# Will this change to a Trainium2 kernel pass its check?

The kernel runs 3 model parts in a row (tinystar, lstm, stablelm) on the 8 cores of one Trainium2 chip. It is written with Tile and Bass and kept as a source tree under src/, which a build step joins into one file. The check builds it, runs it in the instruction-level simulator with the race detector on, and compares the outputs with a reference. The source before the change passes.

## The change

~~~diff
--- a/src/common/consts.py
+++ b/src/common/consts.py
@@ -2,7 +2,7 @@
 from src.common.order import Section
 from src.common.types import BF16, F32, P, Act, Alu
 class Consts:
-    def __init__(self, lanes, arena, first):
+    def __init__(self, lanes, arena, first, rows):
         nc = lanes.nc
         region = arena.region("const")
         self.ident = region.take("ident", [P, P], BF16)
@@ -24,10 +24,12 @@
             n = s.dve.mark(nc.vector.memset(self.minus_half[:], -0.5))
             s.act.wait(s.dve, n)
             self.table(s, Act.Exp)
+            for t in rows:
+                s.dve.mark(nc.vector.memset(t[:], 0.0))
             s.dve.wait(s.pool, made)
             s.dve.mark(nc.vector.tensor_copy(self.ident[:], ident32[:]))
             s.done(s.pool, count, ident32)
-            s.done(s.dve, self.ident, self.ones, self.minus_half, ident32)
+            s.done(s.dve, self.ident, self.ones, self.minus_half, ident32, *rows)
     def load_core(self, s):
         return s.load(self.loaded, self.core[:], self.count[:, bass.ds(self.pid, 1)], self.core, self.count)
     def table(self, s, function):
--- a/src/duet.py
+++ b/src/duet.py
@@ -65,13 +65,13 @@
         return (
             (self.second_drive, self.pump(3), self.drive(1, low), self.turn(4)),
             (self.drive(1, high), self.own_inputs, self.columns, self.pump(3), self.drive(2, low), self.turn(2), self.decode.prepare),
-            (self.product(0), self.drive(2, (2,)), self.first_rows, self.pump(2), self.drive(2, (3,)), self.turned_rows(0), self.turn(4)),
+            (self.product(0), self.drive(2, (2,)), self.first_rows, self.drive(2, (3,)), self.turned_rows(0), self.turn(4)),
             (self.pump(3), self.drive(3, low + high), self.turn(2)),
-            (self.own_columns, self.pump(3), self.qkv(0), self.qkv(1), self.rotate),
+            (self.own_columns, self.pump(4), self.qkv(0), self.qkv(1), self.rotate),
             (self.pump(3), self.queries, self.product(1), self.scores(0), self.turned_rows(1), self.rows(0)),
-            (self.pump(3), self.product(2), self.scores(1), self.scores(2), self.rows(1), self.weigh(0), self.weigh(1), self.rows(2), self.spread(0), self.spread(1)),
+            (self.pump(4), self.product(2), self.scores(1), self.scores(2), self.rows(1), self.weigh(0), self.weigh(1), self.rows(2), self.spread(0), self.spread(1)),
             (self.pump(4), self.scores(3), self.rows(3), self.weigh(2), self.weigh(3), self.qkv(2), self.mixed(0), self.mixed(1), self.spread(2),
-             self.taken(0), self.spread(3), self.finished(0), self.mixed(2), self.mixed(3)),
+             self.taken(0), self.finished(0), self.spread(3), self.mixed(2), self.mixed(3)),
         )
     def sends(self):
         ls, sl, gather = self.ls, self.sl, self.exchange.gather
@@ -95,18 +95,18 @@
             else:
                 steps.run(lanes, arena, c, ls, n, self.exchange, pieces, sends)
         with Section(lanes, "mix") as s:
+            self.turned_rows(2)(s)
+            self.product(3)(s)
             self.taken(1)(s)
             self.finished(1)(s)
-            self.turned_rows(2)(s)
         for half in range(2):
             self.exchange.gather(sl.mixall[half][:].rearrange("p r u b -> p r (u b)"), sl.mixt[half][:].rearrange("p u b -> p (u b)"))
-        output.run(lanes, arena, sl, 0)
         with Section(lanes, "rows") as s:
-            self.product(3)(s)
             self.turned_rows(3)(s)
             s.sp.wait(s.act, s.act.n)
         self.exchange.to_first(*(outputs.rows(ls, i) for i in range(2, 4)))
-        output.run(lanes, arena, sl, 1)
+        for half in range(2):
+            output.run(lanes, arena, sl, half)
         outputs.store_tokens()
         for i in range(1, 4):
             outputs.store_rows(i)
--- a/src/schedule.py
+++ b/src/schedule.py
@@ -41,13 +41,13 @@
     stream = Stream(lanes)
     def first(s, c):
         tinystar_load.first(s, ins, c, ts, lanes.dma())
-    c = Consts(lanes, arena, first)
+    c = Consts(lanes, arena, first, (*ts.rows, ls.b_in, sl.bias))
     outputs = Outputs(nc, outs, c.pid)
     stream.add(all_loads(ins, c, ts, ls, sl))
     keys, vectors = Keys(sl), [lanes.dma() for _ in range(2)]
     buffers = [*(t[:] for t in (*ts.kvall, *ts.htx, ts.partx, *ls.xt, *ls.state, sl.x, *sl.mixall, *sl.y2all)), *outputs.buffers()]
     with Exchange(tc, SENDS, buffers) as exchange:
         hand_over = lambda s, ready: lstm_start.turned(s, arena, c, ls, ready)
-        tinystar.run(lanes, arena, c, ts, stream, exchange, ins, vectors, (ls.b_in, sl.bias), ls.y0, hand_over, keys)
+        tinystar.run(lanes, arena, c, ts, stream, exchange, ins, vectors, ls.y0, hand_over, keys)
         Duet(lanes, arena, c, ls, sl, keys, stream, exchange, ins, vectors[0]).run(outputs)
 
--- a/src/tinystar/layers.py
+++ b/src/tinystar/layers.py
@@ -1,7 +1,7 @@
 from src.tinystar import attend, ffn, project, start
 from src.tinystar.config import E, LAYERS
-def run(lanes, arena, c, p, stream, exchange, ins, vectors, rows, y, tail, keys):
-    gap = start.run(lanes, arena, c, p, stream, ins, *vectors, (*p.rows, *rows))
+def run(lanes, arena, c, p, stream, exchange, ins, vectors, y, tail, keys):
+    gap = start.run(lanes, arena, c, p, stream, ins, *vectors)
     for l in range(LAYERS):
         project.run(lanes, arena, c, p, l)
         exchange.gather(p.kvall[l][:], p.kv[:])
--- a/src/tinystar/start.py
+++ b/src/tinystar/start.py
@@ -26,12 +26,10 @@
     s.done(s.dve, gap, p.mask, c.core)
     s.done(s.act, p.maskt, arena.pairs[3])
     s.done(s.pe, arena.pairs[3])
-def run(lanes, arena, c, p, stream, ins, vectors, others, rows):
+def run(lanes, arena, c, p, stream, ins, vectors, others):
     nc = lanes.nc
     gap = arena.region("act", skip=36 * 1024).take("gap", [P, 2 * P], F32)
     gaps(nc, gap)
-    for t in rows:
-        nc.gpsimd.memset(t[:], 0.0)
     with Section(lanes, "start") as s:
         load.first_vectors(s, ins, p, 0, vectors, nc.scalar)
         stream.pump(s, 2)
~~~

## Review

The diff reorders steps in src/duet.py: a pump moves between exchanges, finished(0) now precedes spread(3), and product(3) moves ahead of taken(1). It also moves the zeroing memsets from gpsimd to the vector engine. Which methods do product, turned_rows, taken, finished and pump call?

~~~text
$ cat -n src/duet.py | sed -n '1,80p'
1	from src.common import norm
2	from src.common.order import Section
3	from src.common.types import Act
4	from src.common.warm import warm
5	from src.lstm import cell, project, start, steps
6	from src.stablelm import attend, heads, load, output
7	class Duet:
8	    def __init__(self, lanes, arena, c, ls, sl, keys, stream, exchange, ins, vectors):
9	        self.lanes, self.arena, self.c, self.ls, self.sl, self.stream, self.exchange = lanes, arena, c, ls, sl, stream, exchange
10	        self.keys, self.decode = keys, attend.Decode(lanes.nc, arena, c, sl)
11	        self.own, self.vectors, self.ins = lanes.dma(), vectors, ins
12	    def turn(self, n):
13	        return lambda s: self.keys.turn(s, n)
14	    def pump(self, n):
15	        return lambda s: self.stream.pump(s, n)
16	    def drive(self, i, quarters, step=(0, 1)):
17	        return lambda s: cell.drive(s, self.arena, self.c, self.ls, i, quarters, step)
18	    def second_drive(self, s):
19	        self.drive(0, range(4), (1,))(s)
20	    def columns(self, s):
21	        load.columns(s, self.arena, self.c, self.sl, 4)
22	    def warm(self, n):
23	        def piece(s):
24	            warm(s, self.arena, 5, self.c.ident[:], self.ls.w_back[:, 0, :], n)
25	            s.done(s.pe, self.c.ident)
26	        return piece
27	    def own_inputs(self, s):
28	        project.own_columns(s, self.c, self.ls, s.dve)
29	    def product(self, i):
30	        return lambda s: project.product(s, self.arena, self.c, self.ls, i, 7)
31	    def turned_rows(self, i):
32	        return lambda s: project.turned(s, self.arena, self.c, self.ls, i, 7)
33	    def first_rows(self, s):
34	        project.first_rows(s, self.arena, self.c, self.ls, 6)
35	    def statistics(self, s):
36	        heads.statistics(s, self.sl)
37	    def own_columns(self, s):
38	        load.own_input(s, self.c, self.sl, self.own)
39	    def qkv(self, part):
40	        return lambda s: heads.project(s, self.arena, self.c, self.sl, part)
41	    def rotate(self, s):
42	        heads.rotate(s, self.sl)
43	    def queries(self, s):
44	        heads.spread(s, self.arena, self.c, self.sl, self.decode)
45	    def scores(self, g):
46	        return lambda s: self.decode.scores(s, g)
47	    def rows(self, *groups):
48	        return lambda s: self.decode.rows(s, *groups)
49	    def weigh(self, g):
50	        return lambda s: self.decode.weigh(s, g)
51	    def spread(self, g):
52	        return lambda s: self.decode.spread(s, g)
53	    def mixed(self, g):
54	        return lambda s: self.decode.mix(s, g)
55	    def taken(self, half):
56	        def piece(s):
57	            self.decode.take(s, 2 * half)
58	            self.decode.take(s, 2 * half + 1)
59	            self.decode.new_weights(s, half)
60	        return piece
61	    def finished(self, half):
62	        return lambda s: self.decode.finish(s, half)
63	    def pieces(self):
64	        low, high = (0, 1), (2, 3)
65	        return (
66	            (self.second_drive, self.pump(3), self.drive(1, low), self.turn(4)),
67	            (self.drive(1, high), self.own_inputs, self.columns, self.pump(3), self.drive(2, low), self.turn(2), self.decode.prepare),
68	            (self.product(0), self.drive(2, (2,)), self.first_rows, self.pump(2), self.drive(2, (3,)), self.turned_rows(0), self.turn(4)),
69	            (self.pump(3), self.drive(3, low + high), self.turn(2)),
70	            (self.own_columns, self.pump(3), self.qkv(0), self.qkv(1), self.rotate),
71	            (self.pump(3), self.queries, self.product(1), self.scores(0), self.turned_rows(1), self.rows(0)),
72	            (self.pump(3), self.product(2), self.scores(1), self.scores(2), self.rows(1), self.weigh(0), self.weigh(1), self.rows(2), self.spread(0), self.spread(1)),
73	            (self.pump(4), self.scores(3), self.rows(3), self.weigh(2), self.weigh(3), self.qkv(2), self.mixed(0), self.mixed(1), self.spread(2),
74	             self.taken(0), self.spread(3), self.finished(0), self.mixed(2), self.mixed(3)),
75	        )
76	    def sends(self):
77	        ls, sl, gather = self.ls, self.sl, self.exchange.gather
78	        rows = lambda i: lambda: self.exchange.to_first(self.outputs.rows(ls, i))
79	        tokens, store = lambda: self.outputs.tokens(self.exchange, ls), self.outputs
80	        return ((), (), (lambda: gather(sl.x[:], ls.first[:]),), (), (rows(0),), (), (rows(1), lambda: store.store_rows(0)), (tokens,))
~~~

These lines show product and turned_rows delegate to src/lstm/project.py with 7 as the last argument, and taken, finished and spread go to self.decode; pump totals stay 24 with 3+3+2+3+3+3+3+4 against 3+3+0+3+4+3+4+4. What do project.product, project.turned and project.first_rows write, which arena places do they take, and what do they wait on?

~~~text
$ cat -n src/lstm/project.py | sed -n '1,60p'
1	import concourse.bass as bass
2	from src.common import moves
3	from src.common.types import P, Act
4	from src.lstm.config import AHEAD, FT, KT, PER, SEQS
5	def own_columns(s, c, p, lane):
6	    for i, n in enumerate(AHEAD):
7	        src = p.xt[i][:].rearrange("p r (n f b) -> p n f r b", f=FT, b=PER)[:, :, bass.ds(c.pid % FT, 1)]
8	        out = p.xown[:, i:i + n, :].rearrange("p n (f r b) -> p n f r b", f=1, r=8)
9	        lane.mark((s.lanes.nc.scalar.copy if lane is s.act else s.lanes.nc.vector.tensor_copy)(out, src))
10	    s.done(lane, p.xown, *p.xt)
11	def product(s, arena, c, p, i, bank):
12	    nc = s.lanes.nc
13	    ps = arena.bank(bank)[:, 0:2 * SEQS]
14	    s.claim(s.pe, bank)
15	    for k in range(KT):
16	        nc.tensor.matmul(ps, lhsT=p.w_own[:, k, :], rhs=p.state[i][:, :, k, :], start=k == 0, stop=False)
17	    last = nc.tensor.matmul(ps, lhsT=c.ident[:], rhs=p.xown[:, 2 * i:2 * i + 2, :], start=False, stop=True)
18	    s.act.wait(s.pe, s.pe.mark(last))
19	    s.claim(s.act, "yt read")
20	    for t in range(2):
21	        out, src = p.yt[:, t, :].rearrange("p (b r) -> p r b", r=8), ps[:, t * SEQS:(t + 1) * SEQS].rearrange("p (r b) -> p r b", r=8)
22	        last = nc.scalar.activation(out, src, Act.Identity, bias=p.b_own[:, 0:1])
23	    n = s.act.mark(last)
24	    s.give(bank, s.act)
25	    s.give("yt", s.act, n)
26	    s.done(s.pe, p.w_own, p.state[i], p.xown, c.ident, arena.pairs[bank // 2])
27	    s.done(s.act, p.yt, p.b_own, arena.pairs[bank // 2])
28	def turned(s, arena, c, p, i, bank):
29	    ps = arena.bank16(bank)[0:SEQS, 0:2 * P]
30	    s.claim(s.pe, bank, "yt")
31	    n = moves.turn(s, c, ps, [p.yt[:, t, :] for t in range(2)])
32	    s.give("yt read", s.pe, n)
33	    s.give(bank, s.act, moves.copy_after(s, s.act, p.y1[i][:].rearrange("p t u -> p (t u)"), ps, (s.pe, n)))
34	    s.done(s.pe, p.yt, c.ident, arena.pairs[bank // 2])
35	    s.hand(s.act, p.y1[i])
36	    s.done(s.act, arena.pairs[bank // 2])
37	def first_rows(s, arena, c, p, bank):
38	    ps = arena.bank16(bank)[:, 0:P]
39	    s.claim(s.pe, bank, "yt")
40	    n = moves.turn(s, c, ps, [p.yt[:].rearrange("p t b -> p (t b)")[:, 0:P]])
41	    s.give(bank, s.dve, moves.copy_after(s, s.dve, p.first[:], ps, (s.pe, n)))
42	    s.done(s.pe, p.yt)
43	    s.hand(s.dve, p.first)
~~~

Lines 11-43 of src/lstm/project.py show product claims bank 7 and yt read, writes p.yt and gives yt, while turned and first_rows claim yt. The diff zeroes ls.b_in, sl.bias and ts.rows on the vector engine. Where is rows placed, and which lines write or read rows and yt?

~~~text
$ grep -rnE '\bb_in\b|\bbias\b ?=|sl\.bias|p\.bias|\.rows\b|\byt\b|yt read|minus_half|ident32' src
src/duet.py:48:        return lambda s: self.decode.rows(s, *groups)
src/duet.py:71:            (self.pump(3), self.queries, self.product(1), self.scores(0), self.turned_rows(1), self.rows(0)),
src/duet.py:72:            (self.pump(3), self.product(2), self.scores(1), self.scores(2), self.rows(1), self.weigh(0), self.weigh(1), self.rows(2), self.spread(0), self.spread(1)),
src/duet.py:73:            (self.pump(4), self.scores(3), self.rows(3), self.weigh(2), self.weigh(3), self.qkv(2), self.mixed(0), self.mixed(1), self.spread(2),
src/duet.py:78:        rows = lambda i: lambda: self.exchange.to_first(self.outputs.rows(ls, i))
src/duet.py:108:        self.exchange.to_first(*(outputs.rows(ls, i) for i in range(2, 4)))
src/tinystar/layers.py:4:    gap = start.run(lanes, arena, c, p, stream, ins, *vectors, (*p.rows, *rows))
src/tinystar/project.py:40:            src, bias = out[rows].rearrange("p (m i) -> p m i", i=ROWS), p.vec[l][rows, B_Q + h:B_Q + h + 1]
src/tinystar/project.py:45:                lane.mark(nc.scalar.activation(dst, src, Act.Identity, bias=bias, scale=SCALE))
src/tinystar/plan.py:40:        self.rows = [const.take(f"ts_rows{l}", [P, 2 * D], BF16) for l in range(LAYERS)]
src/tinystar/ffn.py:17:    out, bias = arena.bank(2 + h)[:, 0:part.stop - part.start], p.rows[l][:, row + part.start:row + part.stop]
src/tinystar/ffn.py:56:                                                              bias=p.vec[l][:, B_UP + t:B_UP + t + 1]))
src/tinystar/ffn.py:72:        s.done(s.pe, p.mix, p.rows[l], c.ones, pairs[1], c.ident)
src/tinystar/ffn.py:81:        s.done(s.act, p.vec[l], pairs[3], c.spark, c.minus_half)
src/tinystar/ffn.py:93:        s.done(s.pe, p.ht, p.htx[l], *downs, p.hid, p.rows[l], c.ones, *pairs)
src/tinystar/ffn.py:110:        s.done(s.pe, p.hid, p.partx, p.rows[l], pairs[1], c.ident, c.ones)
src/tinystar/load.py:28:        load(p.rows[l][0:1, h * D:(h + 1) * D], ins["tinystar_" + name][l:l + 1, :])
src/tinystar/load.py:29:    s.done(lane, p.rows[l], p.other16[l])
src/schedule.py:31:    w_back, w_in, h0a, h0b, c0, b_row, b_in, w_own = lstm_load.loads(ins, c, ls)
src/schedule.py:35:    return [*first, *second[:3], w_back, w_in, h0a, h0b, b_in, w_own, *second[3:], c0, b_row, *keys[:12], *w_q, *keys[12:], *w_k,
src/schedule.py:51:        tinystar.run(lanes, arena, c, ts, stream, exchange, ins, vectors, (ls.b_in, sl.bias), ls.y0, hand_over, keys)
src/common/norm.py:15:    lanes.nc.gpsimd.tensor_tensor(p.rstd[:], p.rstd[:], c.minus_half[:], Alu.pow)
src/common/norm.py:26:    return lane.mark(nc.scalar.activation(out, ps, Act.Identity, bias=bias, scale=gain))
src/common/order.py:49:        lane.mark(lane.engine.copy(c.spark[:], c.minus_half[:]) if lane is self.act else lane.engine.engine_nop())
src/common/consts.py:11:        self.minus_half = region.take("minus_half", [P, 1], F32)
src/common/consts.py:12:        ident32 = self.ident32 = region.take("ident32", [P, P], F32)
src/common/consts.py:20:            n = s.pool.mark(nc.gpsimd.memset(ident32[:], 0.0))
src/common/consts.py:22:            made = s.pool.mark(nc.gpsimd.affine_select(ident32[:], ident32[:], [[-1, P]], Alu.not_equal, 1.0, base=0, channel_multiplier=1))
src/common/consts.py:24:            n = s.dve.mark(nc.vector.memset(self.minus_half[:], -0.5))
src/common/consts.py:28:            s.dve.mark(nc.vector.tensor_copy(self.ident[:], ident32[:]))
src/common/consts.py:29:            s.done(s.pool, count, ident32)
src/common/consts.py:30:            s.done(s.dve, self.ident, self.ones, self.minus_half, ident32)
src/common/consts.py:34:        s.act.mark(s.lanes.nc.scalar.activation(self.spark[:], self.minus_half[:], function))
src/common/consts.py:35:        s.done(s.act, self.spark, self.minus_half)
src/lstm/project.py:19:    s.claim(s.act, "yt read")
src/lstm/project.py:21:        out, src = p.yt[:, t, :].rearrange("p (b r) -> p r b", r=8), ps[:, t * SEQS:(t + 1) * SEQS].rearrange("p (r b) -> p r b", r=8)
src/lstm/project.py:22:        last = nc.scalar.activation(out, src, Act.Identity, bias=p.b_own[:, 0:1])
src/lstm/project.py:25:    s.give("yt", s.act, n)
src/lstm/project.py:27:    s.done(s.act, p.yt, p.b_own, arena.pairs[bank // 2])
src/lstm/project.py:30:    s.claim(s.pe, bank, "yt")
(66 lines in all)
~~~

Lines 25-27 of src/lstm/project.py and the grep show yt given by act and reclaimed by pe; 66 lines were cut at 40, so the placement of b_in and yt was not shown. How do claim, give, done and hand in src/common/order.py order accesses, within a section and between sections?

~~~text
$ cat -n src/common/order.py | sed -n '1,80p'
1	class Lane:
2	    def __init__(self, engine, sem):
3	        self.engine, self.sem, self.n, self.seen = engine, sem, 0, {}
4	    def mark(self, inst, by=1):
5	        inst.then_inc(self.sem, by)
6	        self.n += by
7	        return self.n
8	    def wait(self, other, n):
9	        if n > self.seen.get(other, 0):
10	            self.engine.wait_ge(other.sem, n)
11	            self.seen[other] = n
12	    def wait_self(self):
13	        self.wait(self, self.n)
14	class Lanes:
15	    def __init__(self, tc, dmas):
16	        nc = tc.nc
17	        self.tc, self.nc = tc, nc
18	        self.spare = [tc.alloc_semaphore(f"dma{i}") for i in range(dmas)]
19	        self.pe = Lane(nc.tensor, tc.alloc_semaphore("lane_pe"))
20	        self.act = Lane(nc.scalar, tc.alloc_semaphore("lane_act"))
21	        self.dve = Lane(nc.vector, tc.alloc_semaphore("lane_dve"))
22	        self.pool = Lane(nc.gpsimd, tc.alloc_semaphore("lane_pool"))
23	        self.sp = Lane(nc.sync, None)
24	        self.dmas = []
25	    def dma(self):
26	        lane = Lane(None, self.spare.pop(0))
27	        self.dmas.append(lane)
28	        return lane
29	class Section:
30	    def __init__(self, lanes, name):
31	        self.lanes, self.name, self.keys, self.credits, self.arrivals = lanes, name, {}, {}, {}
32	        self.ends, self.hands, self.banks = {}, [], {}
33	        self.pe, self.act, self.dve, self.pool, self.sp = lanes.pe, lanes.act, lanes.dve, lanes.pool, lanes.sp
34	    def _all(self):
35	        return [self.pe, self.act, self.dve, self.pool, self.sp, *self.lanes.dmas]
36	    def __enter__(self):
37	        for lane in self._all():
38	            lane.n, lane.seen = 0, {}
39	        self.guard = self.lanes.tc.tile_critical(name=self.name, done=self.keys)
40	        self.guard.__enter__()
41	        return self
42	    def done(self, lane, *tensors):
43	        self.banks.update({(lane, t.name): (lane.n, t) for t in tensors if t.name.startswith("banks")})
44	        self.ends.setdefault(lane, {}).update((t.name, t) for t in tensors if not t.name.startswith("banks"))
45	    def hand(self, lane, *tensors, skip=0):
46	        self.hands.append((lane, lane.n + skip, tensors))
47	    def alone(self, c, lane, *tensors):
48	        self.hand(lane, *tensors)
49	        lane.mark(lane.engine.copy(c.spark[:], c.minus_half[:]) if lane is self.act else lane.engine.engine_nop())
50	    def early(self, lane, *tensors):
51	        lane.engine.clobber_nop([lane.engine.lower_ap(t[:]) for t in tensors])
52	    def give(self, what, lane, n=None):
53	        self.credits.setdefault(what, []).append((lane, lane.n if n is None else n))
54	    def claim(self, lane, *what):
55	        for one in what:
56	            for other, n in self.credits.pop(one, ()):
57	                lane.wait(other, n)
58	    def arrived(self, lane, tensor):
59	        for dma, n in self.arrivals.get(tensor.name, ()):
60	            lane.wait(dma, n)
61	    def load(self, lane, out, in_, *tensors, engine=None, run=None):
62	        cap = {"max_dma_last_dim": run} if run else {}
63	        n = lane.mark((engine or self.lanes.nc.sync).dma_start(out=out, in_=in_, **cap), 16)
64	        if tensors:
65	            self.done(lane, *tensors)
66	        return n
67	    def __exit__(self, *args):
68	        if args[0] is None:
69	            for (lane, _), (n, bank) in self.banks.items():
70	                self.keys.setdefault((lane.sem, n), []).append(bank[:])
71	            for lane, n, tensors in self.hands:
72	                self.keys.setdefault((lane.sem, min(n, lane.n)), []).extend(t[:] for t in tensors)
73	            for lane in self._all():
74	                if lane.n:
75	                    self.keys.setdefault((lane.sem, lane.n), []).extend(t[:] for t in self.ends.get(lane, {}).values())
76	        return self.guard.__exit__(*args)
~~~

Lines 31-76 of src/common/order.py show credits live inside one Section, so an unmatched claim makes no wait; each Section passes its done keys to tile_critical. In the changed mix section, pe waits through bank 7 before product(3). How do pieces and sends reach mix in run, and which sections follow?

~~~text
$ cat -n src/duet.py | sed -n '80,125p'
80	        return ((), (), (lambda: gather(sl.x[:], ls.first[:]),), (), (rows(0),), (), (rows(1), lambda: store.store_rows(0)), (tokens,))
81	    def run(self, outputs):
82	        self.outputs = outputs
83	        lanes, arena, c, ls, sl = self.lanes, self.arena, self.c, self.ls, self.sl
84	        start.send_inputs(ls, self.exchange)
85	        with Section(lanes, "start_state") as s:
86	            start.start_state(s, arena, c, ls)
87	            c.table(s, Act.Exp)
88	            load.small(s, self.ins, sl, self.vectors)
89	            self.keys.turn(s, 6)
90	        for n, (pieces, sends) in enumerate(zip(self.pieces(), self.sends())):
91	            if n == 3:
92	                steps.run(lanes, arena, c, ls, n, self.exchange, pieces, sends, (self.statistics,), lambda: norm.power(lanes, c, sl))
93	                with Section(lanes, "centre") as s:
94	                    heads.turned(s, arena, c, sl)
95	            else:
96	                steps.run(lanes, arena, c, ls, n, self.exchange, pieces, sends)
97	        with Section(lanes, "mix") as s:
98	            self.taken(1)(s)
99	            self.finished(1)(s)
100	            self.turned_rows(2)(s)
101	        for half in range(2):
102	            self.exchange.gather(sl.mixall[half][:].rearrange("p r u b -> p r (u b)"), sl.mixt[half][:].rearrange("p u b -> p (u b)"))
103	        output.run(lanes, arena, sl, 0)
104	        with Section(lanes, "rows") as s:
105	            self.product(3)(s)
106	            self.turned_rows(3)(s)
107	            s.sp.wait(s.act, s.act.n)
108	        self.exchange.to_first(*(outputs.rows(ls, i) for i in range(2, 4)))
109	        output.run(lanes, arena, sl, 1)
110	        outputs.store_tokens()
111	        for i in range(1, 4):
112	            outputs.store_rows(i)
113	        self.exchange.to_first(*((sl.y2all[half][rows], sl.y2[half][rows], lambda r, half=half, rows=rows: sl.y2all[half][rows, r, :])
114	                                 for half, rows in enumerate((slice(0, 64), slice(64, 128)))))
115	        for half in range(2):
116	            outputs.store_last(sl.y2all[half], half)
~~~

The claims in src/lstm/project.py use yt, yt read and banks 7 and 6, and lines 52-62 of src/duet.py send spread, taken and finished to decode from src/stablelm/attend.py. Which banks and names does src/stablelm/attend.py claim or give, and on which engine lanes?

~~~text
$ grep -rnE 'def |claim|give|bank|done\(|hand|early|alone|wait|nc\.' src/stablelm/attend.py
7:    def __init__(self, nc, arena, c, p):
10:    def note(self, s, lane, *key):
12:    def follow(self, s, lane, *key):
14:            lane.wait(other, n)
15:    def prepare(self, s):
17:            s.dve.mark(self.nc.vector.memset(t[:], 0.0))
18:        s.done(s.dve, self.p.qx, *self.p.px)
19:    def scores(self, s, g):
20:        nc, p, bank = self.nc, self.p, SCORES[g]
21:        s.claim(s.pe, bank)
22:        ps = self.arena.bank(bank)[:, 0:P].rearrange("p (h b) -> p h b", b=PER)
24:            s.claim(s.pe, ("turned", keys.name))
29:                last = nc.tensor.matmul(ps[:, :, b % PER], lhsT=keys[:, b % CHUNK, :, t], rhs=p.qx[:, t, :, b], start=b % PER + t == 0,
34:            s.give(keys.name, s.pe)
35:        s.done(s.pe, p.qx, self.arena.pairs[bank // 2], *p.keys[PARTS * g:PARTS * (g + 1)])
36:    def turned_scores(self, g):
37:        return self.arena.bank(SCORES[g])[:, P:2 * P]
38:    def rows(self, s, *groups):
42:            counts.append(moves.copy(s, s.act, p.scores[:, g, :], self.arena.bank(SCORES[g])[:, 0:P]))
43:            s.done(s.act, p.scores, self.arena.pairs[SCORES[g] // 2])
45:            s.pe.wait(s.act, n)
46:            s.pe.mark(self.nc.tensor.transpose(self.turned_scores(g), p.scores[:, g, :], self.c.ident32[:]))
48:            s.done(s.pe, p.scores, self.arena.pairs[SCORES[g] // 2], self.c.ident32)
49:    def weigh(self, s, g):
53:        s.dve.mark(nc.vector.reduce_max(col(1), self.turned_scores(g), axis=Axis.X))
54:        s.dve.wait_self()
55:        n = s.dve.mark(nc.vector.tensor_scalar(col(1), col(1), col(0), -SCALE, Alu.max, Alu.mult))
56:        s.act.wait(s.dve, n)
57:        s.act.mark(nc.scalar.activation(p.weights[:, g, :], self.turned_scores(g), Act.Exp, bias=col(1), scale=SCALE, accum_out=col(3)))
58:        s.act.mark(nc.scalar.activation(col(2), col(0), Act.Exp, bias=col(1), scale=SCALE))
59:        s.give(SCORES[g], s.act)
61:        s.done(s.dve, p.stat, pair)
62:        s.done(s.act, p.stat, p.weights, pair)
63:    def spread(self, s, g):
67:        s.dve.mark(nc.vector.tensor_tensor(col(4), col(3), col(2), Alu.add))
68:        s.dve.wait_self()
69:        s.dve.mark(nc.vector.reciprocal(col(4), col(4)))
70:        s.dve.wait_self()
71:        s.dve.mark(nc.vector.tensor_scalar(p.weights[:, g, :], p.weights[:, g, :], col(4), None, Alu.mult))
72:        s.dve.mark(nc.vector.tensor_tensor(col(5), col(2), col(4), Alu.mult))
(76 lines in all)
~~~

Lines 97-109 of src/duet.py show mix first ran taken(1), finished(1), turned_rows(2); lines 49-72 of src/stablelm/attend.py show weigh and spread use marks on dve, and weigh gives its SCORES bank back at act's count. Which counts and banks do note, follow and spread use?

~~~text
$ cat -n src/stablelm/attend.py | sed -n '1,80p'
1	from src.common import moves
2	from src.common.types import P, Act, Alu, Axis
3	from src.stablelm.config import CHUNK, E, HEADS, OWN, PARTS, PER, SCALE
4	from src.stablelm.heads import regroup
5	SCORES = MIX = (4, 5, 0, 1)
6	class Decode:
7	    def __init__(self, nc, arena, c, p):
8	        self.nc, self.arena, self.c, self.p = nc, arena, c, p
9	        self.counts = {}
10	    def note(self, s, lane, *key):
11	        self.counts.setdefault((s, *key), []).append((lane, lane.n))
12	    def follow(self, s, lane, *key):
13	        for other, n in self.counts.get((s, *key), ()):
14	            lane.wait(other, n)
15	    def prepare(self, s):
16	        for t in (self.p.qx, *self.p.px):
17	            s.dve.mark(self.nc.vector.memset(t[:], 0.0))
18	        s.done(s.dve, self.p.qx, *self.p.px)
19	    def scores(self, s, g):
20	        nc, p, bank = self.nc, self.p, SCORES[g]
21	        s.claim(s.pe, bank)
22	        ps = self.arena.bank(bank)[:, 0:P].rearrange("p (h b) -> p h b", b=PER)
23	        for keys in p.keys[PARTS * g:PARTS * (g + 1)]:
24	            s.claim(s.pe, ("turned", keys.name))
25	        self.follow(s, s.pe, "queries")
26	        for b in range(g * PER, (g + 1) * PER):
27	            keys = p.keys[b // CHUNK]
28	            for t in range(2):
29	                last = nc.tensor.matmul(ps[:, :, b % PER], lhsT=keys[:, b % CHUNK, :, t], rhs=p.qx[:, t, :, b], start=b % PER + t == 0,
30	                                        stop=b % PER + t == PER, skip_group_check=True)
31	        s.pe.mark(last)
32	        self.note(s, s.pe, "scored", g)
33	        for keys in p.keys[PARTS * g:PARTS * (g + 1)]:
34	            s.give(keys.name, s.pe)
35	        s.done(s.pe, p.qx, self.arena.pairs[bank // 2], *p.keys[PARTS * g:PARTS * (g + 1)])
36	    def turned_scores(self, g):
37	        return self.arena.bank(SCORES[g])[:, P:2 * P]
38	    def rows(self, s, *groups):
39	        p, counts = self.p, []
40	        for g in groups:
41	            self.follow(s, s.act, "scored", g)
42	            counts.append(moves.copy(s, s.act, p.scores[:, g, :], self.arena.bank(SCORES[g])[:, 0:P]))
43	            s.done(s.act, p.scores, self.arena.pairs[SCORES[g] // 2])
44	        for g, n in zip(groups, counts):
45	            s.pe.wait(s.act, n)
46	            s.pe.mark(self.nc.tensor.transpose(self.turned_scores(g), p.scores[:, g, :], self.c.ident32[:]))
47	            self.note(s, s.pe, "rows", g)
48	            s.done(s.pe, p.scores, self.arena.pairs[SCORES[g] // 2], self.c.ident32)
49	    def weigh(self, s, g):
50	        nc, p, pair = self.nc, self.p, self.arena.pairs[SCORES[g] // 2]
51	        col = lambda i: p.stat[:, i, g:g + 1]
52	        self.follow(s, s.dve, "rows", g)
53	        s.dve.mark(nc.vector.reduce_max(col(1), self.turned_scores(g), axis=Axis.X))
54	        s.dve.wait_self()
55	        n = s.dve.mark(nc.vector.tensor_scalar(col(1), col(1), col(0), -SCALE, Alu.max, Alu.mult))
56	        s.act.wait(s.dve, n)
57	        s.act.mark(nc.scalar.activation(p.weights[:, g, :], self.turned_scores(g), Act.Exp, bias=col(1), scale=SCALE, accum_out=col(3)))
58	        s.act.mark(nc.scalar.activation(col(2), col(0), Act.Exp, bias=col(1), scale=SCALE))
59	        s.give(SCORES[g], s.act)
60	        self.note(s, s.act, "weighed", g)
61	        s.done(s.dve, p.stat, pair)
62	        s.done(s.act, p.stat, p.weights, pair)
63	    def spread(self, s, g):
64	        nc, p = self.nc, self.p
65	        col = lambda i: p.stat[:, i, g:g + 1]
66	        self.follow(s, s.dve, "weighed", g)
67	        s.dve.mark(nc.vector.tensor_tensor(col(4), col(3), col(2), Alu.add))
68	        s.dve.wait_self()
69	        s.dve.mark(nc.vector.reciprocal(col(4), col(4)))
70	        s.dve.wait_self()
71	        s.dve.mark(nc.vector.tensor_scalar(p.weights[:, g, :], p.weights[:, g, :], col(4), None, Alu.mult))
72	        s.dve.mark(nc.vector.tensor_tensor(col(5), col(2), col(4), Alu.mult))
73	        s.dve.wait_self()
74	        s.dve.mark(nc.vector.transpose(p.back[:, g, :], p.weights[:, g, :]))
75	        s.dve.wait_self()
76	        src = p.back[:, g, :].rearrange("p (r s b) -> p r s b", r=2, s=2)
77	        out = p.px[g][:].rearrange("p r (h s) b -> p h r s b", s=2)
78	        s.act.wait(s.dve, s.dve.n)
79	        for h in range(HEADS):
80	            rows = slice(h * PER, (h + 1) * PER)
~~~

Lines 49-80 of src/stablelm/attend.py show spread(g) writes stat columns, weights and back on dve, following weighed g, and then makes act wait for dve; they did not show mix, take, new_weights or finish. What do those write and read, what do they follow, and does finish(0) before spread(3) or product(3) before take(2) touch one tile or bank unordered?

~~~text
$ cat -n src/stablelm/attend.py | sed -n '80,150p'
80	            rows = slice(h * PER, (h + 1) * PER)
81	            moves.copy(s, s.dve if h < 2 else s.act, out[rows, h], src[rows])
82	        for lane in (s.act, s.dve):
83	            self.note(s, lane, "spread", g)
84	            s.done(lane, p.stat, p.weights, p.back, p.px[g])
85	    def mix(self, s, g):
86	        nc, p, bank = self.nc, self.p, MIX[g]
87	        s.claim(s.pe, bank)
88	        self.follow(s, s.pe, "spread", g)
89	        ps = self.arena.bank(bank)[:, 0:8 * PER]
90	        for b in range(g * PER, (g + 1) * PER):
91	            values, at = p.values[b // CHUNK], b % PER * 8
92	            s.arrived(s.pe, values)
93	            for pair in range(2):
94	                last = nc.tensor.matmul(ps[:, at:at + 8], lhsT=values[:, b % CHUNK, pair * P:(pair + 1) * P], rhs=p.px[g][:, pair, :, b % PER],
95	                                        start=at == 0 and pair == 0, stop=b % PER == PER - 1 and pair == 1, skip_group_check=True)
96	        s.pe.mark(last)
97	        self.note(s, s.pe, "mixed", g)
98	        s.done(s.pe, p.px[g], self.arena.pairs[bank // 2], *p.values[PARTS * g:PARTS * (g + 1)])
99	    def take(self, s, g):
100	        p, pair = self.p, self.arena.pairs[MIX[g] // 2]
101	        src = self.arena.bank(MIX[g])[:, 0:8 * PER].rearrange("p (b h s) -> p s h b", h=HEADS, s=2)
102	        for t, lane in enumerate((s.act, s.dve)):
103	            rows = slice(t * E, (t + 1) * E)
104	            self.follow(s, lane, "mixed", g)
105	            moves.copy(s, lane, p.m1[rows, :, g * PER:(g + 1) * PER], src[rows, t])
106	            self.note(s, lane, "taken", g)
107	            s.give(MIX[g], lane)
108	            s.done(lane, p.m1, pair)
109	    def new_weights(self, s, half):
110	        rows = slice(half * 64, half * 64 + 64)
111	        for g in (2 * half, 2 * half + 1):
112	            self.follow(s, s.dve, "spread", g)
113	        s.dve.wait_self()
114	        s.claim(s.pe, 6)
115	        s.give(6, s.dve, regroup(s, self.p, self.arena.bank(6), self.p.stat[:, 5, :], self.p.stat[:, 6, :], half, rows))
116	    def finish(self, s, half):
117	        nc, p = self.nc, self.p
118	        rows = slice(half * 64, half * 64 + 64)
119	        for g in (2 * half, 2 * half + 1):
120	            self.follow(s, s.pe, "taken", g)
121	        s.claim(s.pe, 2 + half)
122	        ps = self.arena.bank(2 + half)[rows, 0:OWN]
123	        for h in range(HEADS):
124	            last = nc.tensor.matmul(ps[:, h * E:(h + 1) * E], lhsT=p.m1[:, h, rows], rhs=p.stack[:], start=h == 0, stop=h == 3, skip_group_check=True)
125	        n = s.pe.mark(last)
126	        heads = lambda t: t.rearrange("p (h e) -> p h e", e=E)
127	        new = heads(p.qkv[rows, 2 * OWN:])
128	        s.claim(s.dve, "qkv")
129	        s.dve.wait_self()
130	        s.dve.mark(nc.vector.tensor_tensor(heads(p.mix32[rows, :]), new, p.stat[rows, 6, :].unsqueeze(2).to_broadcast([64, HEADS, E]), Alu.mult))
131	        s.dve.wait_self()
132	        s.dve.wait(s.pe, n)
133	        n = s.dve.mark(nc.vector.tensor_tensor(p.mixb[rows, :], p.mix32[rows, :], ps, Alu.add))
134	        s.claim(s.pe, 7)
135	        s.pe.wait(s.dve, n)
136	        out = self.arena.bank16(7)[:, 0:P]
137	        n = moves.turn(s, self.c, out, [p.mixb[rows, u * P:(u + 1) * P] for u in range(2)], rows)
138	        s.give(7, s.dve, moves.copy_after(s, s.dve, p.mixt[half][:].rearrange("p u b -> p (u b)"), out, (s.pe, n)))
139	        s.done(s.pe, p.m1, p.stack, p.mixb, self.c.ident, self.arena.pairs[1], self.arena.pairs[3])
140	        s.alone(self.c, s.dve, p.mixt[half])
141	        s.done(s.dve, p.mix32, p.mixb, p.stat, p.qkv, self.arena.pairs[1], self.arena.pairs[3])
~~~

Lines 116-141 of src/stablelm/attend.py show finish claims bank 7 on pe, which product(3) gives back at act's count, and spread(3) has stat columns 4 and 5 while finish reads column 6, so neither reorder collides there. Pump counts after pieces 2 to 5 fall from 8, 11, 14, 17 to 6, 9, 13, 16: which loads does src/schedule.py put at those places?

~~~text
$ cat -n src/schedule.py | sed -n '1,53p'
1	from src.common.arena import Arena
2	from src.common.consts import Consts
3	from src.common.exchange import Exchange
4	from src.common.order import Lanes
5	from src.common.stream import RING, Stream, split
6	from src.duet import Duet
7	from src.outputs import Outputs
8	from src.lstm import load as lstm_load
9	from src.lstm import start as lstm_start
10	from src.lstm.config import STEPS
11	from src.lstm.plan import Plan as LstmPlan
12	from src.stablelm import load as stablelm_load
13	from src.stablelm.keys import Keys
14	from src.stablelm.plan import Plan as StablelmPlan
15	from src.tinystar import layers as tinystar
16	from src.tinystar import load as tinystar_load
17	from src.tinystar.plan import Plan as TinystarPlan
18	SENDS = 2 + 2 * 2 + 2 + STEPS + 1 + 1 + STEPS // 2 + 2 + 2
19	DMAS = RING + 5
20	def all_loads(ins, c, ts, ls, sl):
21	    first, second = tinystar_load.loads(ins, ts, 0), tinystar_load.loads(ins, ts, 1)
22	    keys = stablelm_load.cache(sl.raw, ins["stablelm_k_past"], lambda out, src: split(out, src, 4))
23	    values = stablelm_load.cache(sl.values, ins["stablelm_v_past"], lambda out, src: split(out, src, 4))
24	    w_q, w_k, w_v, w_o = stablelm_load.weights(ins, sl)
25	    slots = ts.slots.tensors
26	    for i, load in enumerate(values[12:]):
27	        load.over(sl.keys[i])
28	    for i, slot in ((0, 5), (2, 2), (4, 3), (6, 4)):
29	        for load in values[i:i + 2]:
30	            load.over(slots[slot])
31	    w_back, w_in, h0a, h0b, c0, b_row, b_in, w_own = lstm_load.loads(ins, c, ls)
32	    for slot, loads in ((0, w_q), (1, w_k), (6, (c0, *w_v))):
33	        for load in loads:
34	            load.over(slots[slot])
35	    return [*first, *second[:3], w_back, w_in, h0a, h0b, b_in, w_own, *second[3:], c0, b_row, *keys[:12], *w_q, *keys[12:], *w_k,
36	            *values[:8], *w_v, *values[8:], *w_o]
37	def run(tc, ins, outs):
38	    nc = tc.nc
39	    arena, lanes = Arena(nc), Lanes(tc, DMAS)
40	    ts, ls, sl = TinystarPlan(arena), LstmPlan(arena), StablelmPlan(arena)
41	    stream = Stream(lanes)
42	    def first(s, c):
43	        tinystar_load.first(s, ins, c, ts, lanes.dma())
44	    c = Consts(lanes, arena, first)
45	    outputs = Outputs(nc, outs, c.pid)
46	    stream.add(all_loads(ins, c, ts, ls, sl))
47	    keys, vectors = Keys(sl), [lanes.dma() for _ in range(2)]
48	    buffers = [*(t[:] for t in (*ts.kvall, *ts.htx, ts.partx, *ls.xt, *ls.state, sl.x, *sl.mixall, *sl.y2all)), *outputs.buffers()]
49	    with Exchange(tc, SENDS, buffers) as exchange:
50	        hand_over = lambda s, ready: lstm_start.turned(s, arena, c, ls, ready)
51	        tinystar.run(lanes, arena, c, ts, stream, exchange, ins, vectors, (ls.b_in, sl.bias), ls.y0, hand_over, keys)
52	        Duet(lanes, arena, c, ls, sl, keys, stream, exchange, ins, vectors[0]).run(outputs)
~~~

Lines 20-36 of src/schedule.py show the queue: tinystar and lstm loads, partly interleaved, then keys[:12], w_q, keys[12:], w_k, values[:8], w_v, the rest, w_o. Whether turn(4) and qkv(0) now precede their loads depends on all pump sites. Where are pumps and turns called, and how are the raw, yt, b_in and bias tiles placed?

~~~text
$ grep -rnE '[^.]stream\.pump\(|keys\.turn\(|def (pump|turn|cache|weights|first_vectors|first|loads)\(|take\(f?"(yt|b_in|bias|raw|keys|sl_raw|xown|y1|ls_yt|lstm_yt)|\byt ?=|\.yt,? ?=|self\.raw|RING ?=|\.b_in ?=|self\.bias ?=|self\.b_in|b_in\b.*=|self\.turned|while |p\.raw' src
src/duet.py:12:    def turn(self, n):
src/duet.py:13:        return lambda s: self.keys.turn(s, n)
src/duet.py:14:    def pump(self, n):
src/duet.py:68:            (self.product(0), self.drive(2, (2,)), self.first_rows, self.pump(2), self.drive(2, (3,)), self.turned_rows(0), self.turn(4)),
src/duet.py:71:            (self.pump(3), self.queries, self.product(1), self.scores(0), self.turned_rows(1), self.rows(0)),
src/duet.py:89:            self.keys.turn(s, 6)
src/duet.py:100:            self.turned_rows(2)(s)
src/duet.py:106:            self.turned_rows(3)(s)
src/tinystar/layers.py:17:            ffn.run(lanes, arena, c, p, l, stream, exchange, (2, 2, 0), y, tail, lambda s: keys.turn(s, 14))
src/tinystar/start.py:37:        stream.pump(s, 2)
src/tinystar/start.py:58:        stream.pump(s, loads)
src/tinystar/ffn.py:71:        stream.pump(s, loads[0])
src/tinystar/ffn.py:96:        stream.pump(s, loads[1])
src/tinystar/ffn.py:109:        stream.pump(s, loads[2])
src/tinystar/attend.py:12:        self.scored, self.topped, self.based, self.turned, self.weighed, self.mixed = ({} for _ in range(6))
src/tinystar/attend.py:66:    def turn(self, g, unit):
src/tinystar/attend.py:77:        self.turned[g, unit] = s.pe.mark(last)
src/tinystar/attend.py:81:        s.act.wait(s.pe, self.turned[g, unit])
src/tinystar/attend.py:133:        stream.pump(s, loads)
src/tinystar/load.py:5:def first(s, ins, c, p, lane):
src/tinystar/load.py:11:def first_vectors(s, ins, p, l, lane, engine=None):
src/tinystar/load.py:54:def loads(ins, p, l):
src/schedule.py:31:    w_back, w_in, h0a, h0b, c0, b_row, b_in, w_own = lstm_load.loads(ins, c, ls)
src/schedule.py:42:    def first(s, c):
src/common/norm.py:18:def turn(s, c, bank, ps, tiles, ready):
src/common/moves.py:2:def turn(s, c, out, tiles, rows=slice(0, P)):
src/common/stream.py:1:RING = 10
src/common/stream.py:36:    def pump(self, s, n=1):
src/lstm/cell.py:20:            last = nc.tensor.matmul(out, lhsT=p.b_in[:, q * P:(q + 1) * P], rhs=c.ones[:, 0:SEQS], start=False, stop=False, skip_group_check=True)
src/lstm/plan.py:21:        self.yt = act.take("ls_yt", [P, 2, SEQS], BF16)
src/lstm/plan.py:26:        self.b_in = const.take("ls_b_in", [P, 4 * P], BF16)
src/lstm/load.py:10:def loads(ins, c, p):
src/lstm/load.py:11:    bias = ins["lstm_b_in"].rearrange("(o g c u) -> o g c u", o=1, g=4, c=8)
src/lstm/load.py:12:    b_in = Load(p.b_in, *((p.b_in[0:1, q * P:(q + 1) * P], bias[:, q, bass.ds(c.pid, 1), :].rearrange("o c u -> o (c u)")) for q in range(4)))
src/build.py:26:    while todo:
src/stablelm/plan.py:10:        self.bias = const.take("sl_bias", [P, 3 * OWN], BF16)
src/stablelm/plan.py:21:        self.raw = [keys.take(f"sl_raw{i}", [P, CHUNK, RUN], BF16) for i in range(BATCH // CHUNK)]
src/stablelm/attend.py:46:            s.pe.mark(self.nc.tensor.transpose(self.turned_scores(g), p.scores[:, g, :], self.c.ident32[:]))
src/stablelm/attend.py:53:        s.dve.mark(nc.vector.reduce_max(col(1), self.turned_scores(g), axis=Axis.X))
src/stablelm/attend.py:57:        s.act.mark(nc.scalar.activation(p.weights[:, g, :], self.turned_scores(g), Act.Exp, bias=col(1), scale=SCALE, accum_out=col(3)))
(44 lines in all)
~~~

The greps put b_in, bias and ts_rows in the const region and yt at src/lstm/plan.py:21; the raw tiles are in a keys region, and the counts passed to keys.turn add up to 14+6+4+2+4+2 = 32. The changed mix section keeps yt live across the mixall gathers and not only until turned_rows(2). Where in src/lstm/plan.py does yt lie, and which tiles share its region?

~~~text
$ cat -n src/lstm/plan.py | sed -n '1,50p'
1	from src.common.types import BF16, F32, P
2	from src.lstm.config import AHEAD, FT, HID, KT, PER, SEQS, STEPS
3	class Plan:
4	    def inputs(self, n, k):
5	        src = self.xt[0] if n == 0 else self.xt[1]
6	        return src[:].rearrange("p r (n f b) -> p n f r b", f=FT, b=PER)[:, max(n - 1, 0), k]
7	    def __init__(self, arena):
8	        early = arena.region("act", skip=3072)
9	        self.xt = [early.take(f"ls_xt{i}", [P, 8, n * FT * PER], BF16) for i, n in enumerate(AHEAD)]
10	        act = arena.region("act", skip=12 * 1024)
11	        self.state = [act.take(f"ls_state{i}", [P, 2, KT, SEQS], BF16) for i in range(4)]
12	        h0t = act.at
13	        self.h0t = act.take("ls_h0t", [P, KT, SEQS], BF16)
14	        self.xown = arena.place("ls_xown", [P, STEPS, SEQS], BF16, h0t)
15	        act = arena.region("act", skip=36 * 1024)
16	        self.send = [act.take(f"ls_send{i}", [P, SEQS], BF16) for i in range(2)]
17	        self.cell = [act.take(f"ls_cell{i}", [P, SEQS], F32) for i in range(2)]
18	        self.gate = act.take("ls_gate", [P, 4, SEQS], F32)
19	        self.prod = act.take("ls_prod", [P, 2, SEQS], F32)
20	        self.xsend = act.take("ls_xsend", [P, STEPS, FT, PER], BF16)
21	        self.yt = act.take("ls_yt", [P, 2, SEQS], BF16)
22	        self.y1 = [act.take(f"ls_y1{i}", [SEQS, 2, P], BF16) for i in range(4)]
23	        self.y0 = arena.region("act", skip=46080).take("y0", [P, FT * P], BF16)
24	        const = arena.region("const", skip=11 * 1024)
25	        self.w_own = const.take("ls_w_own", [P, KT, P], BF16)
26	        self.b_in = const.take("ls_b_in", [P, 4 * P], BF16)
27	        self.b_own = const.take("ls_b_own", [P, 1], F32)
28	        raw = arena.region("raw")
29	        self.w_in = raw.take("ls_w_in", [P, KT, 4 * P], BF16)
30	        self.w_back = raw.take("ls_w_back", [P, KT, 4 * P], BF16)
31	        keys = arena.region("keys", skip=60 * 1024 + P)
32	        self.h0 = [keys.take(f"ls_h0{i}", [SEQS, HID // 2], BF16) for i in range(2)]
33	        late = arena.region("ring", skip=62 * 1024)
34	        self.c0 = late.take("ls_c0", [SEQS, P], BF16)
35	        self.b_row = late.take("ls_b_row", [1, P], BF16)
36	        self.first = late.take("ls_first", [P, P], BF16)
~~~

Lines 10-22 of src/lstm/plan.py place yt in act from skip 36*1024, after send, cell, gate, prod and xsend, and state at 12*1024; b_in is in const from skip 11*1024. Which tiles does src/stablelm/plan.py place in act and const?

~~~text
$ cat -n src/stablelm/plan.py | sed -n '1,65p'
1	from src.common.types import BF16, F32, P
2	from src.stablelm.config import BATCH, CHUNK, GROUPS, HALF, HEADS, KT, OWN, PER, ROT, RUN
3	KB = 1024
4	VALUES = (("ring", 45 * KB), ("ring", 18 * KB), ("ring", 27 * KB), ("ring", 36 * KB), ("raw", 0), ("ring", 0), ("keys", 0), ("keys", 8 * KB))
5	class Plan:
6	    def __init__(self, arena):
7	        const = arena.region("const", skip=14 * KB + 512)
8	        self.rows = const.take("sl_rows", [2 * KT, P], BF16)
9	        self.vec = const.take("sl_vec", [P, 2 * KT], F32)
10	        self.bias = const.take("sl_bias", [P, 3 * OWN], BF16)
11	        self.cs16 = const.take("sl_cs16", [P, 4, ROT], BF16)
12	        self.cs = const.take("sl_cs", [P, 4, ROT], F32)
13	        self.stack = const.take("sl_stack", [P, OWN // HEADS], BF16)
14	        self.place = const.take("sl_place", [P, PER], F32)
15	        self.quarter = const.take("sl_quarter", [P, GROUPS], F32)
16	        self.w = [arena.region("ring", skip=skip * KB).take(f"sl_w{n}", [P, KT, OWN], BF16) for n, skip in (("q", 0), ("k", 9), ("v", 54))]
17	        self.w_o = arena.region("ring", skip=9 * KB).take("sl_w_o", [P, KT, OWN], BF16)
18	        keys = arena.region("keys")
19	        self.keys = [keys.take(f"sl_k{i}", [P, CHUNK, P, 2], BF16) for i in range(BATCH // CHUNK)]
20	        keys = arena.region("keys", skip=P)
21	        self.raw = [keys.take(f"sl_raw{i}", [P, CHUNK, RUN], BF16) for i in range(BATCH // CHUNK)]
22	        places = [(name, skip + at) for name, skip in VALUES for at in (0, 4 * KB)]
23	        self.values = [arena.region(name, skip=skip).take(f"sl_v{i}", [P, CHUNK, RUN], BF16) for i, (name, skip) in enumerate(places)]
24	        early = arena.region("act")
25	        self.x = early.take("sl_x", [P, 8, P], BF16)
26	        self.xown = early.take("sl_xown", [P, OWN], BF16)
27	        self.st = early.take("sl_st", [P, 2, 6], F32)
28	        self.mv = early.take("sl_mv", [P, 2], F32)
29	        self.rstd = early.take("sl_rstd", [P, 1], F32)
30	        self.stat = early.take("sl_stat", [P, 8, GROUPS], F32)
31	        self.ht = arena.region("act", skip=26112).take("sl_ht", [P, KT, P], BF16)
32	        early = arena.region("act", skip=26112 + 4 * KB)
33	        self.qkv = early.take("sl_qkv", [P, 3 * OWN], F32)
34	        self.rot = early.take("sl_rot", [P, 2, 8 * 2 * ROT], F32)
35	        self.qd = early.take("sl_qd", [P, OWN], BF16)
36	        self.qx = early.take("sl_qx", [P, 2, HEADS, BATCH], BF16)
37	        assert early.at <= arena.region("act", skip=36 * KB).at
38	        late = arena.region("act", skip=8 * KB)
39	        self.y2all = [late.take(f"sl_y2all{i}", [P, 8, OWN], BF16) for i in range(2)]
40	        self.xn = arena.region("act", skip=43904).take("sl_xn", [P, HALF], BF16)
41	        dead = arena.region("const", skip=2 * KB)
42	        self.scores = dead.take("sl_scores", [P, GROUPS, P], F32)
43	        self.back = dead.take("sl_back", [P, GROUPS, P], BF16)
44	        self.weights = dead.take("sl_weights", [P, GROUPS, P], BF16)
45	        self.px = [dead.take(f"sl_px{g}", [P, 2, 8, PER], BF16) for g in range(GROUPS)]
46	        self.conv = dead.take("sl_conv", [P, 2, P], F32)
47	        assert dead.at <= arena.region("const", skip=11 * KB).at
48	        late = arena.region("act", skip=16 * KB)
49	        self.m1 = late.take("sl_m1", [P, HEADS, P], BF16)
50	        self.mix32 = late.take("sl_mix32", [P, OWN], F32)
51	        self.mixb = late.take("sl_mixb", [P, OWN], BF16)
52	        self.mixt = [late.take(f"sl_mixt{i}", [P, 2, P // 2], BF16) for i in range(2)]
53	        self.y2 = [late.take(f"sl_y2{i}", [P, OWN], BF16) for i in range(2)]
54	        late = arena.region("act", skip=3 * KB)
55	        self.mixall = [late.take(f"sl_mixall{i}", [P, 8, 2, P // 2], BF16) for i in range(2)]
~~~

src/stablelm/plan.py shows bias in const from 14*KB+512; qkv, rot, qd and qx are asserted to end by 36*KB, and yt starts above skip 36*1024, while xn starts at 43904. Tile sizes from config were not printed, nor src/stablelm/keys.py. Does the changed kernel pass the check?

## Verdict

1. The change moves product(3) from rows to mix, after turned_rows(2), puts finished(0) before spread(3), shifts pumps, and moves row memsets to dve.
2. yt: one buffer, src/lstm/plan.py:21. Inside mix, act waits at project.py:18 for a pe count marked after the turn, so the overwrite waits; the claim of "yt read" (line 19) asks for the turn's earlier count and adds no wait (order.py:9). In rows the "yt" claim has no credit; the act done key at line 27 likely makes Tile order the read.
3. Bank 7: turned, product and finish give and claim it in that order (project.py:14, 24, 30, 33; attend.py:134, 138). No cycle shows: act and PE wait on earlier counts.
4. state[3] and xown are read earlier than before. Their arrival in mix relies on Tile; likely ordered.
5. finish(0) uses stat column 6; spread(3) writes columns 4 and 5. taken(0) already preceded spread(3).
6. Pumps: cumulative counts never exceed the old ones and meet again at 20 and 24. If the last pump ends the queue, at most 18 loads follow the first 6; sixteen values, w_v and w_o make at least 18, so keys, w_q and w_k are pumped by then. This weighs most; src/common/stream.py stays unread, so it is partly open.
7. Row memsets have a dve done key in Consts. The Consts first load was not opened; the p.rows load at src/tinystar/load.py:28 lies beyond first. Likely harmless.

Forecast: passes.

## The check

~~~text
tile_stack_tinystar_lstm_stablelm.py: 35 modules, 1679 lines
Relative error of output 0 in the simulator: 4.565e-03
Relative error of output 1 in the simulator: 4.891e-03
Relative error of output 2 in the simulator: 5.973e-03
1 passed
~~~

## What the pass rests on

The check passed with relative errors 4.565e-03, 4.891e-03 and 5.973e-03. Line 21 of src/lstm/plan.py makes yt one buffer, and at line 18 of src/lstm/project.py act waits for a pe count that follows the turn, so the yt read claim alone likely decides nothing. Does the order of turned_rows(2) and product(3) in mix carry the result?

The order in mix keeps rows of product(2) until turned_rows(2) has read them from the single buffer yt. With product(3) first, act writes the projection of state[3] over yt at lines 21-22 of src/lstm/project.py; the yt read claim finds no credit in that section and cannot hold it back. turned_rows(2) then waits for yt and bank 7, so both accesses are ordered, but it copies the newer projection into y1[2], and turned_rows(3) copies the same into y1[3]. The kernel should end with wrong values in the LSTM output.

~~~diff
--- a/src/duet.py
+++ b/src/duet.py
@@ -95,8 +95,8 @@
             else:
                 steps.run(lanes, arena, c, ls, n, self.exchange, pieces, sends)
         with Section(lanes, "mix") as s:
+            self.product(3)(s)
             self.turned_rows(2)(s)
-            self.product(3)(s)
             self.taken(1)(s)
             self.finished(1)(s)
         for half in range(2):
~~~

Wrong values: the build and the run should finish without a race or a deadlock, and the comparison should fail on the LSTM output, likely output 1, because y1[2] holds the rows of product(3); the other two outputs should stay within tolerance.

~~~text
tile_stack_tinystar_lstm_stablelm.py: 35 modules, 1679 lines
Relative error of output 0 in the simulator: 4.565e-03
Relative error of output 1 in the simulator: 5.658e-01
Relative error of output 2 in the simulator: 5.973e-03
E   AssertionError: relative error 5.658289e-01 > 2e-2 in output 1
E   assert 0.565828928141875 < 0.02
1 failed
~~~

## Why

The LSTM rows go through one buffer, yt (src/lstm/plan.py:21). In the changed mix section of src/duet.py, turned_rows(2) stands before product(3), so the rows of product(2) are turned into y1[2] before act overwrites yt. At src/lstm/project.py:18, act waits for a pe count marked after that turn; the yt read claim at line 19 asks for the earlier count of the turn itself. With the two calls swapped, yt held the rows of product(3) when turned_rows(2) read it; output 1 ended at a relative error of 5.658e-01, while outputs 0 and 2 kept theirs. That run isolates the order, not either wait; the moved memsets, the pumps and finished(0) before spread(3) were not isolated. In these runs, output 1 held where turned_rows(2) preceded product(3) on the single yt, and failed where product(3) came first.

Read before the verdict: src/duet.py:1-80, src/lstm/project.py:1-60, src/common/order.py:1-80, src/duet.py:80-125, src/stablelm/attend.py:1-80, src/stablelm/attend.py:80-150, src/schedule.py:1-53, src/lstm/plan.py:1-50, src/stablelm/plan.py:1-65.
